# Will this change to a Trainium2 kernel pass its check?

The kernel runs 3 model parts in a row (bertl, olmo1, exaone) on the 8 cores of one Trainium2 chip. It is written with Tile and Bass and kept as a source tree under src/, which a build step joins into one file. The check builds it, runs it in the instruction-level simulator with the race detector on, and compares the outputs with a reference. The source before the change passes.

## The change

~~~diff
--- a/src/bertl/chain.py
+++ b/src/bertl/chain.py
@@ -1,4 +1,5 @@
 from src.bertl import attn, inp, mlp, norm, out, qkv
+from src.bertl.config import FT, KT
 from src.common.order import Step
 def chain(s):
     def step(name, run, cost, wait=0.0, **kw):
@@ -12,16 +13,16 @@
         step("sc1", lambda k, s: attn.scores(k, s, 1), 0.6, 0.7),
         step("own", inp.flip_own, 0.3),
         step("mix0", lambda k, s: attn.mix(k, s, 0), 1.6, 0.6),
-        step("mix1", lambda k, s: attn.mix(k, s, 1), 1.6, 3.5),
+        step("mix1", lambda k, s: attn.mix(k, s, 1), 1.6, 6.0),
         step("o", norm.project, 3.0, 0.8),
         step("ln1m", norm.ln1_mean, 0.4, 1.6),
         step("ln1v", norm.ln1_var, 0.4, 8.0),
-        step("up", mlp.up, 6.4, 0.6),
-        step("down", mlp.down, 6.4, 7.0),
+        *(step(f"up{m}", lambda k, s, m=m: mlp.up(k, s, m), 1.6, 0.6 if m == FT - 1 else 0.0, bulk=True) for m in range(FT)),
+        *(step(f"down{m}", lambda k, s, m=m: mlp.down(k, s, m), 0.8, 8.0 if m == KT - 1 else 0.0, bulk=True) for m in range(KT)),
         step("fold", norm.fold, 2.0, 1.4),
         step("ln2m", norm.ln2_mean, 0.4, 1.6),
         step("ln2v", norm.ln2_var, 0.4, 2.4),
     ]
 def tail(s):
-    return [Step(f"b.out.{s}", lambda k: out.out(k, s), 0.7, 0.0, needs=(f"b.ln2v.{s}",))]
+    return [Step(f"b.out.{s}", lambda k: out.out(k, s), 0.7, 0.0, needs=(f"b.ln2v.{s}", "o.u1.B"))]
 
--- a/src/bertl/inp.py
+++ b/src/bertl/inp.py
@@ -14,10 +14,10 @@
         out.append((t[c * OWN + HEAD : (c + 1) * OWN], tail[c]))
     return out
 def own(k):
-    x, pid = k.ins["bertl_x"], k.nc.scalar.partition_id()
-    k.nc.scalar.dma_start(out=k.sb["b.xo.B"][:], in_=x[bass.ds(pid * OWN + T, OWN), :])
-    k.nc.scalar.dma_start(out=k.sb["b.xo.A"][:HEAD, :], in_=x[bass.ds(pid * HEAD, HEAD), :])
-    k.nc.scalar.dma_start(out=k.sb["b.xo.A"][HEAD:, :], in_=x[bass.ds(pid * TAIL + CORES * HEAD, TAIL), :])
+    x, pid = k.ins["bertl_x"], k.nc.sync.partition_id()
+    k.nc.sync.dma_start(out=k.sb["b.xo.B"][:], in_=x[bass.ds(pid * OWN + T, OWN), :])
+    k.nc.sync.dma_start(out=k.sb["b.xo.A"][:HEAD, :], in_=x[bass.ds(pid * HEAD, HEAD), :])
+    k.nc.sync.dma_start(out=k.sb["b.xo.A"][HEAD:, :], in_=x[bass.ds(pid * TAIL + CORES * HEAD, TAIL), :])
 def flip(k, s):
     t, xT = k.sb[f"b.xtok.{s}"], k.sb[f"b.xT.{s}"]
     for kt in range(KT):
--- a/src/bertl/mlp.py
+++ b/src/bertl/mlp.py
@@ -2,18 +2,15 @@
 from src.common import exchange
 from src.common.types import ACT, P
 from src.common.vectors import column
-def up(k, s):
-    w, hid = k.sb["b.wup"], k.sb[f"b.hid.{s}"]
+def up(k, s, m):
+    w, hid, ps = k.sb["b.wup"], k.sb[f"b.hid.{s}"], k.bank("mlp", (CORES, OWN))
     hT = k.sb[f"b.hT.{s}"][:].rearrange("p c (k t) -> p c k t", k=KT)
-    for m in range(FT):
-        ps = k.bank("mlp", (CORES, OWN))
-        k.chain(ps[:], [(w[:, kt, m * P : (m + 1) * P], hT[:, :, kt, :]) for kt in range(KT)])
-        k.act(out=hid[:, m, :], in_=ps[:].rearrange("p c t -> p (c t)"), func=ACT.Gelu_apprx_tanh, bias=column(k, "bertl_b_up")[:, m : m + 1])
-def down(k, s):
-    w, hid = k.sb["b.wdn"], k.sb[f"b.hid.{s}"]
-    for m in range(KT):
-        ps = k.bank("mlp", (T,))
-        k.chain(ps[:], [(w[:, kt, m * P : (m + 1) * P], hid[:, kt, :]) for kt in range(FT)])
-        exchange.to_owners(k, k.sb[f"b.sendd.{s}"][:], ps[:], m, KT)
-    exchange.scatter(k, k.sb[f"b.recvd.{s}"][:], k.sb[f"b.sendd.{s}"][:], stream=s)
+    k.chain(ps[:], [(w[:, kt, m * P : (m + 1) * P], hT[:, :, kt, :]) for kt in range(KT)])
+    k.act(out=hid[:, m, :], in_=ps[:].rearrange("p c t -> p (c t)"), func=ACT.Gelu_apprx_tanh, bias=column(k, "bertl_b_up")[:, m : m + 1])
+def down(k, s, m):
+    w, hid, ps = k.sb["b.wdn"], k.sb[f"b.hid.{s}"], k.bank("mlp", (T,))
+    k.chain(ps[:], [(w[:, kt, m * P : (m + 1) * P], hid[:, kt, :]) for kt in range(FT)])
+    exchange.to_owners(k, k.sb[f"b.sendd.{s}"][:], ps[:], m, KT)
+    if m == KT - 1:
+        exchange.scatter(k, k.sb[f"b.recvd.{s}"][:], k.sb[f"b.sendd.{s}"][:], stream=s)
 
--- a/src/bertl/out.py
+++ b/src/bertl/out.py
@@ -11,8 +11,8 @@
     exchange.gather(k, buf[:, :, :], tok[:], "R p f -> S R p f", stream="out")
     dst = k.outs[0]
     if s == "B":
-        nc.scalar.dma_start(out=dst[T:, :], in_=buf[:, :, :].rearrange("c t d -> (c t) d"))
+        nc.sync.dma_start(out=dst[T:, :], in_=buf[:, :, :].rearrange("c t d -> (c t) d"))
     else:
-        nc.scalar.dma_start(out=dst[: CORES * HEAD, :].rearrange("(c t) d -> c t d", c=CORES), in_=buf[:, :HEAD, :])
-        nc.scalar.dma_start(out=dst[CORES * HEAD : T, :].rearrange("(c t) d -> c t d", c=CORES), in_=buf[:, HEAD:, :])
+        nc.sync.dma_start(out=dst[: CORES * HEAD, :].rearrange("(c t) d -> c t d", c=CORES), in_=buf[:, :HEAD, :])
+        nc.sync.dma_start(out=dst[CORES * HEAD : T, :].rearrange("(c t) d -> c t d", c=CORES), in_=buf[:, HEAD:, :])
 
--- a/src/bertl/plan.py
+++ b/src/bertl/plan.py
@@ -5,8 +5,8 @@
     out = [
         Buf("b.wqkv", (3, KT, P), BF, "start", both("b.v")),
         Buf("b.wo", (KT, KT * P), BF, "start", both("b.o")),
-        Buf("b.wup", (KT, FT * P), BF, "start", both("b.up")),
-        Buf("b.wdn", (FT, KT * P), BF, "start", both("b.down")),
+        Buf("b.wup", (KT, FT * P), BF, "start", both(f"b.up{FT - 1}")),
+        Buf("b.wdn", (FT, KT * P), BF, "start", both(f"b.down{KT - 1}")),
     ]
     for s in "AB":
         def add(name, free, dtype, first, last, rows=P):
@@ -26,16 +26,16 @@
         add("st", (6, 4), F32, "sc0", "sc1")
         add("mix", (T,), BF, "mix0", "o")
         add("recvm", (CORES, OWN), BF, "mix1", "o")
-        add("sendd", (CORES, KT * OWN), BF, "down", "fold")
-        add("recvd", (CORES, KT * OWN), BF, "down", "fold")
+        add("sendd", (CORES, KT * OWN), BF, "down0", "fold")
+        add("recvd", (CORES, KT * OWN), BF, f"down{KT - 1}", "fold")
         add("h", (KT, OWN), F32, "ln1v", "ln2m")
         add("c", (KT, OWN), F32, "ln1m", "ln2v")
         add("sq", (KT, OWN), BF, "ln1m", "ln2v")
         add("sums", (3, OWN), F32, "o", "ln2v")
-        add("hb", (KT * OWN,), BF, "ln1v", "up")
-        add("hT", (CORES, KT * OWN), BF, "ln1v", "up")
-        add("hid", (FT, T), BF, "up", "down")
-        add("y", (KT, OWN), BF, "ln2v", "o.fold." + s)
+        add("hb", (KT * OWN,), BF, "ln1v", f"up{FT - 1}")
+        add("hT", (CORES, KT * OWN), BF, "ln1v", f"up{FT - 1}")
+        add("hid", (FT, T), BF, "up0", f"down{KT - 1}")
+        out.append(Buf(f"b.y.{s}", (KT, OWN), BF, f"b.ln2v.{s}", (f"o.fold.{s}", f"b.out.{s}")))
         add("ytok", (KT * P,), BF, "out", "out", OWN)
     return out
 
--- a/src/common/exchange.py
+++ b/src/common/exchange.py
@@ -1,12 +1,15 @@
 from src.common.types import CORES, GROUP
+def send(k, dst, src, stream, **pattern):
+    if k.sent is not None:
+        k.tc.hold_ready_signals(GROUP, k.sent, stream=stream)
+    with k.tc.collective(replica_groups=GROUP, shared_outs=[dst], sems=1, stream=stream) as cc:
+        inc = cc.remote_dma_broadcast_einops(dst, src, remote_sem=cc.sems[0], **pattern)
+        k.sent = cc.last_trigger.ins
+        cc.wait_inc(cc.sems[0], inc, acquire=[dst])
 def gather(k, dst, src, pattern="R p f -> S p R f", stream=None):
-    with k.tc.collective(replica_groups=GROUP, shared_outs=[dst], sems=1, stream=stream) as cc:
-        inc = cc.remote_dma_broadcast_einops(dst, src, remote_sem=cc.sems[0], repeat=pattern)
-        cc.wait_inc(cc.sems[0], inc, acquire=[dst])
+    send(k, dst, src, stream, repeat=pattern)
 def scatter(k, dst, src, pattern="R p S f -> S p R f", stream=None):
-    with k.tc.collective(replica_groups=GROUP, shared_outs=[dst], sems=1, stream=stream) as cc:
-        inc = cc.remote_dma_broadcast_einops(dst, src, remote_sem=cc.sems[0], rearrange=pattern)
-        cc.wait_inc(cc.sems[0], inc, acquire=[dst])
+    send(k, dst, src, stream, rearrange=pattern)
 def to_owners(k, send, ps, m, kts):
     view = send.rearrange("p c (m t) -> p c m t", m=kts)
     k.copy(view[:, :, m, :], ps.rearrange("p (c t) -> p c t", c=CORES))
--- a/src/common/kit.py
+++ b/src/common/kit.py
@@ -6,10 +6,9 @@
     def __init__(self, tc, ins, outs, arena, banks):
         self.tc, self.nc, self.ins, self.outs = tc, tc.nc, ins, outs
         self.sb, self.banks, self.turn, self.first = arena, banks, 0, None
-        self.pid_v = self.nc.vector.partition_id()
         self.stream = Stream(self)
         self.held = {}
-        self.table = None
+        self.table = self.sent = None
     def bank(self, use, free, dtype=F32, rows=P):
         return self.banks.get(use, free, dtype, rows)
     def mm(self, out, lhsT, rhs, start, stop):
--- a/src/common/order.py
+++ b/src/common/order.py
@@ -1,5 +1,7 @@
-from dataclasses import dataclass, field
+from dataclasses import dataclass
 from concourse import mybir
+SHORT = 1.3
+SLACK = 0.4
 @dataclass
 class Step:
     name: str
@@ -7,7 +9,7 @@
     cost: float = 0.0
     wait: float = 0.0
     needs: tuple = ()
-    loads: list = field(default_factory=list)
+    bulk: bool = False
     start: float = 0.0
 def weave(chains, fillers=()):
     now, done, out = 0.0, {}, []
@@ -18,10 +20,18 @@
         can = []
         for n, c in enumerate(lists):
             if at[n] < len(c) and all(x in done for x in c[at[n]].needs):
-                ready = max([free[n]] + [done[x] for x in c[at[n]].needs])
-                can.append((max(ready, now), -left[n][at[n]], n))
-        now, _, n = min(can)
-        s = lists[n][at[n]]
+                s = c[at[n]]
+                ready = max([now, free[n]] + [done[x] for x in s.needs])
+                can.append((s.bulk or s.cost > SHORT or n >= len(chains), -left[n][at[n]], ready, n, s))
+        can.sort(key=lambda x: x[:2])
+        due = 1e9
+        for _, _, ready, n, s in can:
+            if ready <= now and (s.bulk or now + s.cost <= due + SLACK):
+                break
+            due = min(due, ready)
+        else:
+            now = min(x[2] for x in can if x[2] > now)
+            continue
         s.start, now = now, now + s.cost
         done[s.name] = free[n] = now + s.wait
         at[n] += 1
--- a/src/common/vectors.py
+++ b/src/common/vectors.py
@@ -9,7 +9,7 @@
     for n in names:
         v = k.ins[n]
         count = v.shape[0] // P
-        nc.scalar.dma_start(out=rows[at : at + count, :], in_=v.rearrange("(k p) -> k p", p=P))
+        nc.gpsimd.dma_start(out=rows[at : at + count, :], in_=v.rearrange("(k p) -> k p", p=P))
         k.vectors[n] = (at, count)
         at += count
     assert at <= P
--- a/src/exaone/load.py
+++ b/src/exaone/load.py
@@ -18,9 +18,9 @@
 def tables(k):
     nc, ins = k.nc, k.ins
     for i, n in enumerate(("g_qn", "g_kn")):
-        nc.scalar.dma_start(out=k.sb["e.gainh"][:, i, :], in_=ins[f"exaone_{n}"][:].partition_broadcast(B))
+        nc.gpsimd.dma_start(out=k.sb["e.gainh"][:, i, :], in_=ins[f"exaone_{n}"][:].partition_broadcast(B))
     for i, n in enumerate(("cos", "sin")):
-        nc.scalar.dma_start(out=k.sb["e.turn"][:, i, :], in_=ins[f"exaone_{n}"][0, :].partition_broadcast(B))
+        nc.gpsimd.dma_start(out=k.sb["e.turn"][:, i, :], in_=ins[f"exaone_{n}"][0, :].partition_broadcast(B))
     gain, h = k.sb["e.gain"], k.sb["e.gainh"]
     nc.gpsimd.tensor_copy(out=gain[:, :G, :], in_=h[:, 0:1, :].broadcast_to([B, G, HD]))
     nc.gpsimd.tensor_copy(out=gain[:, G:, :], in_=h[:, 1:, :])
--- a/src/exaone/out.py
+++ b/src/exaone/out.py
@@ -16,5 +16,5 @@
         for kt in range(8):
             k.flip(tr[:, kt * P : (kt + 1) * P], y2[:, half * 8 + kt, :])
         k.copy(tok[:, half * 8 * P : (half + 1) * 8 * P], tr[:])
-    k.nc.scalar.dma_start(out=k.outs[2][:, :], in_=tok[:])
+    k.nc.sync.dma_start(out=k.outs[2][:, :], in_=tok[:])
 
--- a/src/olmo1/chain.py
+++ b/src/olmo1/chain.py
@@ -23,8 +23,8 @@
     steps += [step(f"sc{h}", at(attn.scores, h), "sc", needs=sees(f"k{h}")) for h in range(HEADS)]
     steps += [step(f"mix{h}", at(attn.mix, h), "mix", needs=sees("v")) for h in range(HEADS)]
     steps += [step("o", oproj.oproj), step("fold", norm.fold), step("lnm", norm.ln_mean), step("lnv", norm.ln_var)]
-    steps += [step(f"{n}{m}", at(run, m), "gu") for m in range(FT) for n, run in (("g", mlp.gate), ("u", mlp.up))]
-    steps += [step(f"down{m}", at(mlp.down, m), "down", wait=(3.5, 12.0)[n] if m == KT - 1 else None) for m in range(KT)]
+    steps += [step(f"{n}{m}", at(run, m), "gu", bulk=True) for m in range(FT) for n, run in (("g", mlp.gate), ("u", mlp.up))]
+    steps += [step(f"down{m}", at(mlp.down, m), "down", wait=(3.5, 12.0)[n] if m == KT - 1 else None, bulk=True) for m in range(KT)]
     return steps + [step("out", out.out)]
 def tail(s):
     return [Step(f"o.tok.{s}", lambda k: out.tokens(k, s), COST["tok"]["AB".index(s)], needs=(f"o.out.{s}",))]
--- a/src/olmo1/load.py
+++ b/src/olmo1/load.py
@@ -16,7 +16,7 @@
     t = k.sb["o.rtok"]
     for i, n in enumerate(("cos", "sin")):
         src = k.ins[f"olmo1_{n}"].rearrange("(i p) e -> p i e", p=P)
-        k.nc.scalar.dma_start(out=t[:, :, i, :64], in_=src)
+        k.nc.gpsimd.dma_start(out=t[:, :, i, :64], in_=src)
 def tables(k):
     nc, t = k.nc, k.sb["o.rtok"]
     nc.vector.tensor_copy(out=t[:, :, :, 64:], in_=t[:, :, :, :64])
--- a/src/olmo1/out.py
+++ b/src/olmo1/out.py
@@ -17,5 +17,5 @@
     buf = nc.dram_tensor(f"y1_{s}", [CORES, own, KT * P], BF)
     exchange.gather(k, buf[:, :, :], tok[:], "R p f -> S R p f", stream="out")
     at = FIRST[s]
-    nc.scalar.dma_start(out=k.outs[1][at : at + TOKENS[s], :], in_=buf[:, :, :].rearrange("c t d -> (c t) d"))
+    nc.sync.dma_start(out=k.outs[1][at : at + TOKENS[s], :], in_=buf[:, :, :].rearrange("c t d -> (c t) d"))
 
--- a/src/schedule.py
+++ b/src/schedule.py
@@ -10,10 +10,10 @@
     "b.k.B": (3,),
     "b.o.B": (0, "o.fetch", "e.tables"),
     "b.o.A": (0, "e.kraw"),
-    "b.up.B": (2, "o.foldq"),
-    "b.up.A": (3, "o.foldk"),
-    "b.down.B": (3, "o.foldv"),
-    "b.down.A": (1,),
+    "b.up0.B": (2, "o.foldq"),
+    "b.up0.A": (3, "o.foldk"),
+    "b.down0.B": (3, "o.foldv"),
+    "b.down0.A": (1,),
     "o.q0.A": (2,),
     "o.q0.B": (2,),
     "o.sc0.B": (0, "e.wqkv"),
~~~

## Review

This first look lists the files under src/ in order to see which files decide memory placement, step order, collectives and queues. Which files exist there?

~~~text
$ wc -l src/*
    1 src/NAME
   24 src/bertl/attn.py
   26 src/bertl/chain.py
   12 src/bertl/config.py
   32 src/bertl/inp.py
   12 src/bertl/load.py
   18 src/bertl/mlp.py
   42 src/bertl/norm.py
   17 src/bertl/out.py
   40 src/bertl/plan.py
   18 src/bertl/qkv.py
  206 src/build.py
   72 src/common/arena.py
   23 src/common/consts.py
   18 src/common/exchange.py
    4 src/common/gated.py
   41 src/common/kit.py
   25 src/common/norms.py
   32 src/common/order.py
    2 src/common/reduce.py
   11 src/common/softmax.py
   14 src/common/stream.py
   17 src/common/types.py
   27 src/common/vectors.py
   49 src/exaone/attn.py
   10 src/exaone/cache.py
   21 src/exaone/chain.py
   14 src/exaone/config.py
   31 src/exaone/load.py
   17 src/exaone/mlp.py
   25 src/exaone/oproj.py
   19 src/exaone/out.py
   50 src/exaone/plan.py
   28 src/exaone/qkv.py
   18 src/main.py
   24 src/olmo1/attn.py
   32 src/olmo1/chain.py
   11 src/olmo1/config.py
    9 src/olmo1/fold.py
   32 src/olmo1/load.py
   24 src/olmo1/mlp.py
   34 src/olmo1/norm.py
   10 src/olmo1/oproj.py
   20 src/olmo1/out.py
   59 src/olmo1/plan.py
   25 src/olmo1/qkv.py
   71 src/schedule.py
 1367 total
~~~

The listing shows src/schedule.py with 71 lines, src/common/arena.py with 72 and src/common/order.py with 32. This look reads src/schedule.py. How are the steps woven, the fillers attached, and the arena and loads driven by step names?

~~~text
$ cat -n src/schedule.py | sed -n '1,71p'
1	from src.bertl import chain as b, inp as b_inp, load as b_load, plan as b_plan
2	from src.common import consts, vectors
3	from src.common.order import Step, weave
4	from src.common.types import ENG
5	from src.exaone import chain as e, load as e_load, plan as e_plan
6	from src.exaone.config import VECTORS as E_VECTORS
7	from src.olmo1 import chain as o, fold as o_fold, load as o_load, plan as o_plan
8	from src.olmo1.config import VECTORS as O_VECTORS
9	EVENTS = {
10	    "b.k.B": (3,),
11	    "b.o.B": (0, "o.fetch", "e.tables"),
12	    "b.o.A": (0, "e.kraw"),
13	    "b.up.B": (2, "o.foldq"),
14	    "b.up.A": (3, "o.foldk"),
15	    "b.down.B": (3, "o.foldv"),
16	    "b.down.A": (1,),
17	    "o.q0.A": (2,),
18	    "o.q0.B": (2,),
19	    "o.sc0.B": (0, "e.wqkv"),
20	    "o.g0.A": (0, "e.wo"),
21	    "o.g2.B": (0, "e.v"),
22	    "o.g4.B": (0, "e.wg"),
23	    "o.g6.B": (0, "e.wu"),
24	    "o.down0.B": (0, "e.wd"),
25	}
26	def begin(k):
27	    names = [f"bertl_{n}" for n in b_load.VECTORS] + [f"olmo1_{n}" for n in O_VECTORS] + [f"exaone_{n}" for n in E_VECTORS]
28	    k.at_olmo1 = 0
29	    b_load.first(k)
30	    consts.build(k)
31	    vectors.load(k, names)
32	    b_inp.own(k)
33	def steps():
34	    flips = e.flips()
35	    flips[0].needs = ("b.o.A", "b.o.B")
36	    tables = o.tables()
37	    tables[0].needs = ("b.o.B",)
38	    fillers = [tables, flips, b.tail("A"), b.tail("B"), o.tail("A"), o.tail("B")]
39	    chains = [b.chain("A") + o.chain("A") + e.chain(), b.chain("B") + o.chain("B")]
40	    chains[1].insert(1, Step("vectors", vectors.flip, 0.2, 0.4))
41	    return [Step("start", begin)] + weave(chains, fillers) + [Step("end", lambda k: None)]
42	def starts(order):
43	    out, left = {}, o_load.chunks()
44	    for s in order:
45	        n, *names = EVENTS.get(s.name, (0,))
46	        out |= dict.fromkeys([c[0] for c in left[:n]] + names, s.name)
47	        left = left[n:]
48	    assert not left
49	    return out
50	def bufs(order):
51	    start = starts(order)
52	    return consts.bufs("start", "end") + vectors.bufs("start", "end") + b_plan.bufs() + o_plan.bufs(start) + e_plan.bufs(start)
53	def event(k, name):
54	    if name.startswith("o.fold"):
55	        o_fold.fold(k, name[-1])
56	    elif name == "o.fetch":
57	        o_load.fetch_tables(k)
58	    elif name == "e.tables":
59	        e_load.tables(k)
60	    else:
61	        e_load.loads(k)[name[2:]]()
62	def run(k, order):
63	    with k.tc.manual_schedule(engines={ENG.PE, ENG.Activation}):
64	        for s in order:
65	            k.first = None
66	            s.run(k)
67	            n, *names = EVENTS.get(s.name, (0,))
68	            k.stream.gate = k.first
69	            o_load.load(k, n)
70	            for x in names:
71	                event(k, x)
~~~

src/schedule.py lines 9 to 71 show that EVENTS names place loads, folds and buffer starts, and that PE and Activation run in manual order at line 63. This look reads src/common/arena.py. How are byte ranges assigned from first and last step names, and is the last name the maximum in the woven order?

~~~text
$ cat -n src/common/arena.py | sed -n '1,72p'
1	from dataclasses import dataclass
2	from src.common.types import BF, F32, P, SIZE, prod
3	LIMIT = 204 * 1024
4	BANK = 2048
5	BANKS = dict(
6	    sc=(0, 1, 2),
7	    tr=(3, 4),
8	    mm=(5, 6),
9	    st=(7,),
10	    mlp=(0, 1, 5, 6),
11	    ex=(2, 3),
12	)
13	@dataclass
14	class Buf:
15	    name: str
16	    free: tuple
17	    dtype: object
18	    first: object
19	    last: object
20	    rows: int = P
21	    @property
22	    def bytes(self):
23	        return -(-prod(self.free) * SIZE[self.dtype] // 64) * 64
24	def both(step):
25	    return f"{step}.A", f"{step}.B"
26	def place(bufs, steps):
27	    when = {s: i for i, s in enumerate(steps)}
28	    at = lambda x: [when[s] for s in ((x,) if isinstance(x, str) else x)]
29	    span = {b.name: (min(at(b.first)), max(at(b.last))) for b in bufs}
30	    assert len(span) == len(bufs), "a name is used twice"
31	    assert all(lo <= hi for lo, hi in span.values()), [n for n, (lo, hi) in span.items() if lo > hi]
32	    length = lambda b: span[b.name][1] - span[b.name][0]
33	    orders = (
34	        lambda b: (span[b.name][0], -b.bytes),
35	        lambda b: (-b.bytes * length(b), span[b.name][0]),
36	        lambda b: (-b.bytes, span[b.name][0]),
37	        lambda b: (-length(b), span[b.name][0]),
38	    )
39	    return min((fill(sorted(bufs, key=o), span) for o in orders), key=lambda x: x[0] > LIMIT)
40	def fill(bufs, span):
41	    done, out, top = [], {}, 0
42	    for b in bufs:
43	        lo, hi = span[b.name]
44	        at = 0
45	        for start, end in sorted((out[o.name], out[o.name] + o.bytes) for o in done if span[o.name][0] <= hi and lo <= span[o.name][1]):
46	            if at + b.bytes <= start:
47	                break
48	            at = max(at, end)
49	        out[b.name] = at
50	        top = max(top, at + b.bytes)
51	        done.append(b)
52	    return top, out
53	class Arena:
54	    def __init__(self, pool, bufs, steps):
55	        self.pool, self.bufs = pool, {b.name: b for b in bufs}
56	        (top, self.at), self.tiles = place(bufs, steps), {}
57	        assert top <= LIMIT, f"the plan takes {top} bytes"
58	    def __getitem__(self, name):
59	        if name not in self.tiles:
60	            b = self.bufs[name]
61	            self.tiles[name] = self.pool.tile([b.rows, *b.free], b.dtype, name=name.replace(".", "_"), offset=self.at[name])
62	        return self.tiles[name]
63	class Banks:
64	    def __init__(self, pool):
65	        self.pool, self.turn, self.count = pool, dict.fromkeys(BANKS, 0), 0
66	    def get(self, use, free, dtype=F32, rows=P):
67	        assert prod(free) * SIZE[dtype] <= BANK
68	        ring = BANKS[use]
69	        bank = ring[self.turn[use] % len(ring)]
70	        self.turn[use] += 1
71	        self.count += 1
72	        return self.pool.tile([rows, *free], dtype, name=f"{use}{bank}_{self.count}", offset=bank * BANK)
~~~

src/common/arena.py lines 26 to 52 show spans made from step positions, with overlap in both span and bytes avoided. This look reads src/common/order.py, whose weave function the change rewrites. What did the old selection guarantee and what fields did it use?

~~~text
$ cat -n src/common/order.py | sed -n '1,32p'
1	from dataclasses import dataclass, field
2	from concourse import mybir
3	@dataclass
4	class Step:
5	    name: str
6	    run: object
7	    cost: float = 0.0
8	    wait: float = 0.0
9	    needs: tuple = ()
10	    loads: list = field(default_factory=list)
11	    start: float = 0.0
12	def weave(chains, fillers=()):
13	    now, done, out = 0.0, {}, []
14	    lists = [*chains, *fillers]
15	    at, free = [0] * len(lists), [0.0] * len(lists)
16	    left = [[sum(0.5 * s.cost + 2 * s.wait for s in c[i:]) if n < len(chains) else -1.0 - n for i in range(len(c))] for n, c in enumerate(lists)]
17	    while any(i < len(c) for i, c in zip(at, lists)):
18	        can = []
19	        for n, c in enumerate(lists):
20	            if at[n] < len(c) and all(x in done for x in c[at[n]].needs):
21	                ready = max([free[n]] + [done[x] for x in c[at[n]].needs])
22	                can.append((max(ready, now), -left[n][at[n]], n))
23	        now, _, n = min(can)
24	        s = lists[n][at[n]]
25	        s.start, now = now, now + s.cost
26	        done[s.name] = free[n] = now + s.wait
27	        at[n] += 1
28	        out.append(s)
29	    return out
30	def after(tc, inst, other, sync=True):
31	    kind = mybir.DependencyClass.Sync if sync else mybir.DependencyClass.NoSync
32	    tc.add_manual_dep(inst, other.name, mybir.DependencyInfo(kind, mybir.DependencyReason.DATA), reason="order")
~~~

src/common/order.py lines 12 to 29 show the old pick by earliest ready time. The hazards are memory spans that miss a reader, DMA queue moves, and the PSUM mlp ring. What needs do the steps of src/olmo1/chain.py declare, and on which fillers?

~~~text
$ cat -n src/olmo1/chain.py | sed -n '1,32p'
1	from src.common.order import Step
2	from src.olmo1 import attn, load, mlp, norm, oproj, out, qkv
3	from src.olmo1.config import FT, HEADS, KT
4	COST = dict(
5	    hnm=(0.4, 0.4), hnv=(0.4, 0.4), q=(1.1, 3.2), v=(1.2, 3.2), sc=(0.2, 0.8), mix=(0.4, 2.0), o=(2.2, 6.4),
6	    fold=(1.2, 3.4), lnm=(0.4, 0.5), lnv=(0.5, 0.9), gu=(1.1, 3.2), down=(0.55, 1.6), out=(1.2, 3.4), tok=(1.2, 1.4),
7	)
8	WAIT = dict(
9	    hnm=(1.4, 1.6), hnv=(5.0, 8.0), q=(0.0, 0.0), k=(1.8, 2.4), v=(0.2, 0.4), sc=(1.8, 2.4), mix=(0.5, 0.8), o=(4.0, 12.0),
10	    fold=(0.8, 1.6), lnm=(1.4, 2.6), lnv=(6.0, 13.0), gu=(0.0, 0.0), down=(0.0, 0.0), out=(6.0, 2.0), tok=(0.0, 0.0),
11	)
12	def chain(s):
13	    n = "AB".index(s)
14	    def step(name, run, key=None, wait=None, **kw):
15	        key = key or name
16	        return Step(f"o.{name}.{s}", lambda k: run(k, s), COST.get(key, COST["q"])[n], WAIT[key][n] if wait is None else wait, **kw)
17	    def at(run, i):
18	        return lambda k, s: run(k, s, i)
19	    steps = [step("hnm", norm.hn_mean), step("hnv", norm.hn_var)]
20	    steps += [step(f"{x}{h}", at(qkv.turned, (x, h)), "k" if x == "k" else "q", needs=("o.tables",)) for h in range(HEADS) for x in "qk"]
21	    steps += [step("v", qkv.v)]
22	    sees = (lambda x: (f"o.{x}.A",)) if s == "B" else (lambda x: ())
23	    steps += [step(f"sc{h}", at(attn.scores, h), "sc", needs=sees(f"k{h}")) for h in range(HEADS)]
24	    steps += [step(f"mix{h}", at(attn.mix, h), "mix", needs=sees("v")) for h in range(HEADS)]
25	    steps += [step("o", oproj.oproj), step("fold", norm.fold), step("lnm", norm.ln_mean), step("lnv", norm.ln_var)]
26	    steps += [step(f"{n}{m}", at(run, m), "gu") for m in range(FT) for n, run in (("g", mlp.gate), ("u", mlp.up))]
27	    steps += [step(f"down{m}", at(mlp.down, m), "down", wait=(3.5, 12.0)[n] if m == KT - 1 else None) for m in range(KT)]
28	    return steps + [step("out", out.out)]
29	def tail(s):
30	    return [Step(f"o.tok.{s}", lambda k: out.tokens(k, s), COST["tok"]["AB".index(s)], needs=(f"o.out.{s}",))]
31	def tables():
32	    return [Step("o.tables", load.tables, 0.6, 1.4)]
~~~

This look reads src/olmo1/mlp.py. Which ring holds a tile between a gate step and its up step, and how many banks does each step take?

~~~text
$ cat -n src/olmo1/mlp.py | sed -n '1,24p'
1	from src.common import exchange, gated
2	from src.common.types import CORES, P
3	from src.olmo1.config import DCHUNK, FT, GCHUNK, KT, OWN, TOKENS
4	def half(k, s, n, m):
5	    h2 = k.sb[f"o.h2.{s}"][:].rearrange("p c (k t) -> p c k t", k=KT)
6	    if s == "A":
7	        if (n, m) == ("g", 0):
8	            exchange.side_by_side(k, k.sb["o.h2k.A"][:], k.sb["o.h2.A"][:], 4)
9	        h2 = k.sb["o.h2k.A"][:].rearrange("p k (c t) -> p c k t", c=CORES)
10	    ps, w, at = k.bank("mlp", (CORES, OWN[s])), k.sb[f"o.w{n}{m // GCHUNK}"], m % GCHUNK * P
11	    k.chain(ps[:], [(w[:, kt, at : at + P], h2[:, :, kt, :]) for kt in range(KT)])
12	    return ps[:].rearrange("p c t -> p (c t)")
13	def gate(k, s, m):
14	    k.held["o.g", s] = half(k, s, "g", m)
15	def up(k, s, m):
16	    gated.silu(k, k.sb[f"o.hid.{s}"][:, m, :], k.held.pop(("o.g", s)), half(k, s, "u", m), k.sb[f"o.t{m % 2}.{s}"][:])
17	def down(k, s, m):
18	    hid, send = k.sb[f"o.hid.{s}"], k.sb[f"o.sendd.{s}"]
19	    ps = k.bank("mlp", (TOKENS[s],))
20	    w, at = k.sb[f"o.wd{m // DCHUNK}"], m % DCHUNK * P
21	    k.chain(ps[:], [(w[:, kt, at : at + P], hid[:, kt, :]) for kt in range(FT)])
22	    exchange.to_owners(k, send[:], ps[:], m, KT)
23	    if m == KT - 1:
24	        exchange.scatter(k, k.sb[f"o.recvd.{s}"][:], send[:], stream=s)
~~~

src/olmo1/mlp.py lines 13 to 16 hold o.g from gate to up in the mlp ring (four banks). This look reads src/exaone/chain.py, which extends chain A. What are its costs, waits and needs?

~~~text
$ cat -n src/exaone/chain.py | sed -n '1,21p'
1	from src.common.order import Step
2	from src.exaone import attn, cache, mlp, oproj, out, qkv
3	from src.exaone.config import PAIRS
4	def chain():
5	    last = f"e.flip{PAIRS - 1}"
6	    return [
7	        Step("e.qkv", qkv.qkv, 3.3, 5.0),
8	        Step("e.qT", attn.queries, 0.4, 0.8),
9	        Step("e.sc", attn.scores, 4.5, 3.6, needs=(last,)),
10	        Step("e.pT", attn.flip, 0.7, 0.7),
11	        Step("e.mix", attn.mix, 5.0, 3.2),
12	        Step("e.o", oproj.oproj, 1.1, 3.0),
13	        Step("e.norm", oproj.norm, 0.4, 3.0),
14	        Step("e.gu", mlp.gate_up, 3.6, 1.4),
15	        Step("e.down", mlp.down, 1.8, 6.0),
16	        Step("e.fold", out.fold, 0.9, 0.8),
17	        Step("e.norm2", out.norm, 0.4, 2.6),
18	        Step("e.out", out.out, 1.0),
19	    ]
20	def flips():
21	    return [Step(f"e.flip{j}", lambda k, j=j: cache.flip(k, j), 0.6, 1.0) for j in range(PAIRS)]
~~~

This search lists constant definitions and every bank request in src/. What are FT, KT, HEADS and OWN, and which step functions take banks from mm, mlp or sc?

~~~text
$ grep -rnE '^[A-Z, ]+ = |k\.bank\(|banks\.get' src
src/olmo1/chain.py:4:COST = dict(
src/olmo1/chain.py:8:WAIT = dict(
src/olmo1/norm.py:4:EPS = "c.eps6"
src/olmo1/norm.py:19:        ps = k.bank("mm", (KIN, own))
src/olmo1/config.py:1:KT = 16
src/olmo1/config.py:2:KIN = 8
src/olmo1/config.py:3:HEADS = 2
src/olmo1/config.py:4:FT = 8
src/olmo1/config.py:5:FIRST = dict(A=0, B=128)
src/olmo1/config.py:6:TOKENS = dict(A=128, B=384)
src/olmo1/config.py:7:OWN = dict(A=16, B=48)
src/olmo1/config.py:8:SCALE = 0.088388348
src/olmo1/config.py:9:GCHUNK, DCHUNK = 2, 4
src/olmo1/config.py:10:SHARDS = dict(w_q=(None, 8), w_k=(None, 8), w_v=(None, 8), w_o=(8, None), w_gate=(None, 8), w_up=(None, 8), w_down=(8, None))
src/olmo1/config.py:11:VECTORS = ["g_a", "g_m"]
src/olmo1/mlp.py:10:    ps, w, at = k.bank("mlp", (CORES, OWN[s])), k.sb[f"o.w{n}{m // GCHUNK}"], m % GCHUNK * P
src/olmo1/mlp.py:19:    ps = k.bank("mlp", (TOKENS[s],))
src/olmo1/attn.py:8:        ps = k.bank("sc", (4 * P,))
src/olmo1/attn.py:16:        tr = k.bank("tr", (4, P), BF)
src/olmo1/attn.py:20:    ps = k.bank("mm", (TOKENS[s],))
src/olmo1/load.py:24:        ps = k.bank("tr", (4, P), BF)
src/olmo1/qkv.py:15:    w, flat, ps = k.sb["o.wc"], k.sb[f"o.flat.{s}"], k.bank("mm", (TOKENS[s],))
src/olmo1/qkv.py:23:        ps = k.bank("mm", (2 * P,))
src/olmo1/out.py:13:        ps = k.bank("tr", (KIN * P,), BF, own)
src/olmo1/oproj.py:7:        ps = k.bank("mlp", (TOKENS[s],))
src/main.py:8:ALL = ("core_a", "core_b", "hbm")
src/main.py:9:LAYERS = dict(bertl=BERTL, olmo1=OLMO1, exaone=EXAONE)
src/bertl/norm.py:5:EPS = "c.eps5"
src/bertl/norm.py:12:    ps = k.held["b.z", s] = k.bank("mm", (KT, OWN))
src/bertl/norm.py:30:    h, ps = k.sb[f"b.h.{s}"], k.bank("mm", (KT, OWN))
src/bertl/config.py:1:CORES = 8
src/bertl/config.py:2:KT = 8
src/bertl/config.py:3:T = 384
src/bertl/config.py:4:OWN = 48
src/bertl/config.py:5:HEAD, TAIL = 32, 16
src/bertl/config.py:6:HEADS, HD = 2, 64
src/bertl/config.py:7:FT = 4
src/bertl/config.py:8:STREAMS = "AB"
src/bertl/config.py:9:SHARDS = dict(
src/bertl/mlp.py:9:        ps = k.bank("mlp", (CORES, OWN))
(103 lines in all)
~~~

The bank list shows mlp requested in src/olmo1/oproj.py line 7. Weaving with the printed costs puts o.o.B at 57.7 after the end of o.hnv.A, between o.g4.A and o.u4.A. This look reads oproj.py. How many mlp banks does one o step of chain B request?

~~~text
$ cat -n src/olmo1/oproj.py | sed -n '1,10p'
1	from src.common import exchange
2	from src.common.types import P
3	from src.olmo1.config import HEADS, KT, TOKENS
4	def oproj(k, s):
5	    w, mix, send = k.sb["o.wo"], k.sb[f"o.mix.{s}"], k.sb[f"o.sendo.{s}"]
6	    for m in range(KT):
7	        ps = k.bank("mlp", (TOKENS[s],))
8	        k.chain(ps[:], [(w[:, h, m * P : (m + 1) * P], mix[:, h, :]) for h in range(HEADS)])
9	        exchange.to_owners(k, send[:], ps[:], m, KT)
10	    exchange.scatter(k, k.sb[f"o.recvo.{s}"][:], send[:], stream=s)
~~~

src/olmo1/oproj.py lines 6 and 7 show KT mlp requests per o step, and src/olmo1/config.py line 1 gives KT as 16. Which documentation lines say what a read of a tile does after a later tile took its offset?

~~~text
$ grep -rnE '(offset=|fixed offset|same offset|given offset|explicit offset|at an offset|own offset).*|(read|use|access)[a-z]* (of|to) a? ?(released|stale|freed) tile' docs
(library or docs, not printed)
~~~

The documentation search pointed to docs/trainium-docs/programming-models/02-tile.md lines 29 to 65, on tile offsets, and line 48 says that overlapping offsets are allowed with waits added. This look reads lines 44 to 68. What happens when an older tile is read after a newer tile on the same bytes was written?

~~~text
$ cat -n docs/trainium-docs/programming-models/02-tile.md | sed -n '44,68p'
(library or docs, not printed)
~~~

Line 48 of that page says that, with offset=, the first write to a tile waits for the last use of the tiles written before it on the same bytes. This look reads src/common/gated.py. Which engines read the held gate tile, and in which order?

~~~text
$ cat -n src/common/gated.py | sed -n '1,4p'
1	from src.common.types import ACT
2	def silu(k, out, g, u, t):
3	    k.act(out=t, in_=g, func=ACT.Silu)
4	    k.nc.vector.tensor_mul(out, t, u)
~~~

src/common/gated.py line 3 shows that k.act reads the held gate tile, so Activation is its reader, and line 4 reads the result with the up tile on vector. The question for the run is whether the held gate tile closes a cycle of waits.

## Verdict

1. The change rewrites weave (src/common/order.py) and splits the bertl MLP, so the step order changes. src/olmo1/mlp.py lines 13 to 16 hold a PSUM gate tile from g to u; only step order keeps its bank free.
2. New order, in units after o.hnv.A ends: o.v.B ends at 42.2; o.g0.A runs 42.2 to 43.3. o.mix1.B ends at 56.6 with wait 0.8; o.g4.A ends at 57.7; o.o.B, ready at 57.4 with left 132.1 against about 100, goes before o.u4.A.
3. Banks: o.g4.A holds a bank of the mlp ring (0, 1, 5, 6); o.o.B makes 16 requests on that ring, and the fourth is the bank of o.g4.A.
4. The Tile page says that, with offset=, the first write to a tile waits for the last use of the tiles written before it on the same bytes. That use is the Silu on Activation (src/common/gated.py line 3), traced in the up step. PE and Activation keep manual order (src/schedule.py line 63), so Silu stands behind Activation's share of o.o.B's copies, some of which need matmuls behind the blocked one: a cycle.
5. The y span covers b.out: the change names both o.fold and b.out as its last steps, and src/common/arena.py line 29 takes the maximum.
6. Open: the 204 KiB limit under the new order and the moved DMA queues; weighed lower.

Forecast: deadlock.

## The check

~~~text
tile_stack_bertl_olmo1_exaone.py: 45 modules, 1217 lines
E   concourse.bass_interp.DeadlockException: Deadlock detected!
E   Tile e_wg_2701 (needed by I-3747, InstRemoteWaitInc from src/common/stream.py:10) is waiting for a slot of tag 'offset=0 bytes=16384 bufs=1 align_bytes=32' of pool 'arena' (bufs=1); all of that tag's slots are held by e_kT_1014.
E   Tile sc0_144_1747 (needed by I-1748, InstMatmult from src/common/kit.py:15) is waiting for a slot of tag 'offset=0 bytes=2048 bufs=1 align_bytes=32' of pool 'banks' (bufs=1); all of that tag's slots are held by mlp0_142_1715.
E   If the tiles on a line above must be live at the same time, raise bufs= for their tag or give some of them another tag.
E   If tiles on the same bytes must be live at the same time, give one of them other bytes, for example with offset= or a larger ring window.
Core 0 deadlocked waiting for tile slot e_wg_2701 (space=SB, bytes=2097152, tag=Some("offset=0 bytes=16384 bufs=1 align_bytes=32_arena_95")) in I-3747
Core 0 deadlocked waiting for tile slot sc0_144_1747 (space=PSUM, bytes=262144, tag=Some("offset=0 bytes=2048 bufs=1 align_bytes=32_banks_98")) in I-1748
(cores stuck: [0]; every core's waits and its program are in check.log)
1 failed
~~~

## Finding the cause

The output names two waiting slots: sc0_144_1747 on bank 0 held by mlp0_142_1715, and e_wg_2701 at arena offset 0 held by e_kT_1014. The second could be a follow-on or a fault of its own. Which lines of check.log name these four tiles and the instructions that wait on them?

~~~text
$ grep -rnE 'sc0_144|mlp0_142|e_wg_2701|e_kT_1014|I-1748\b|I-3747\b' check.log
2:Core 0, ins I-1749, InstMatmult from src/common/kit.py:15 deadlocked waiting for instruction I-1748, InstMatmult from src/common/kit.py:15 to start in instruction I-1749
4:Core 0, ins I-1751, InstTensorReduce from src/common/softmax.py:4 deadlocked waiting for instruction I-1748, InstMatmult from src/common/kit.py:15 to complete in instruction I-1751
110:Core 0, ins I-1841, InstMatmult from src/common/kit.py:15 deadlocked waiting for instruction I-1748, InstMatmult from src/common/kit.py:15 to start in instruction I-1841
112:Core 0, ins I-1842, InstMatmult from src/common/kit.py:15 deadlocked waiting for instruction I-1748, InstMatmult from src/common/kit.py:15 to start in instruction I-1842
116:Core 0, ins I-1844, InstTensorReduce from src/common/softmax.py:4 deadlocked waiting for instruction I-1748, InstMatmult from src/common/kit.py:15 to start in instruction I-1844
122:Core 0, ins I-1846, InstActivation from src/common/kit.py:31 deadlocked waiting for instruction I-1748, InstMatmult from src/common/kit.py:15 to start in instruction I-1846
2330:Core 0, ins I-3748, InstNoOp from src/common/stream.py:10 deadlocked waiting for instruction I-3747, InstRemoteWaitInc from src/common/stream.py:10 to start in instruction I-3748
2333:Core 0, ins I-2703, BassTileCriticalSection from src/common/stream.py:10 deadlocked waiting for instruction I-3747, InstRemoteWaitInc from src/common/stream.py:10 to start in instruction I-2703
2335:Core 0, ins I-2705, InstRemoteWaitInc from src/common/stream.py:10 deadlocked waiting for instruction I-3747, InstRemoteWaitInc from src/common/stream.py:10 to complete in instruction I-2705
5858:Core 0, ins I-3382, InstTensorCopy from src/common/kit.py:40 deadlocked waiting for instruction I-3747, InstRemoteWaitInc from src/common/stream.py:10 to start in instruction I-3382
6672:Core 0, ins I-3474, InstTensorCopy from src/common/kit.py:37 deadlocked waiting for instruction I-3747, InstRemoteWaitInc from src/common/stream.py:10 to start in instruction I-3474
6678:Core 0, ins I-3477, InstRemoteDMABroadcastHostgenTriggerAnt from src/common/exchange.py:5 deadlocked waiting for instruction I-3747, InstRemoteWaitInc from src/common/stream.py:10 to start in instruction I-3477
6740:Core 0, ins I-3491, InstTensorCopy from src/common/kit.py:40 deadlocked waiting for instruction I-3747, InstRemoteWaitInc from src/common/stream.py:10 to start in instruction I-3491
6796:Core 0, ins I-3501, InstTensorCopy from src/common/kit.py:37 deadlocked waiting for instruction I-3747, InstRemoteWaitInc from src/common/stream.py:10 to start in instruction I-3501
7950:Core 0, ins I-3615, BassTilePoolBoundary (release boundary of pool banks) from src/main.py:14 deadlocked waiting for instruction I-1748, InstMatmult from src/common/kit.py:15 to complete in instruction I-3615
[cut]
~~~

This look reads src/common/order.py as it stands now. Where in weave can a step be made to keep the turn for the next step of its own chain?

~~~text
$ cat -n src/common/order.py | sed -n '1,44p'
1	from dataclasses import dataclass
2	from concourse import mybir
3	SHORT = 1.3
4	SLACK = 0.4
5	@dataclass
6	class Step:
7	    name: str
8	    run: object
9	    cost: float = 0.0
10	    wait: float = 0.0
11	    needs: tuple = ()
12	    bulk: bool = False
13	    start: float = 0.0
14	def weave(chains, fillers=()):
15	    now, done, out = 0.0, {}, []
16	    lists = [*chains, *fillers]
17	    at, free = [0] * len(lists), [0.0] * len(lists)
18	    left = [[sum(0.5 * s.cost + 2 * s.wait for s in c[i:]) if n < len(chains) else -1.0 - n for i in range(len(c))] for n, c in enumerate(lists)]
19	    while any(i < len(c) for i, c in zip(at, lists)):
20	        can = []
21	        for n, c in enumerate(lists):
22	            if at[n] < len(c) and all(x in done for x in c[at[n]].needs):
23	                s = c[at[n]]
24	                ready = max([now, free[n]] + [done[x] for x in s.needs])
25	                can.append((s.bulk or s.cost > SHORT or n >= len(chains), -left[n][at[n]], ready, n, s))
26	        can.sort(key=lambda x: x[:2])
27	        due = 1e9
28	        for _, _, ready, n, s in can:
29	            if ready <= now and (s.bulk or now + s.cost <= due + SLACK):
30	                break
31	            due = min(due, ready)
32	        else:
33	            now = min(x[2] for x in can if x[2] > now)
34	            continue
35	        s.start, now = now, now + s.cost
36	        done[s.name] = free[n] = now + s.wait
37	        at[n] += 1
38	        out.append(s)
39	    return out
40	def after(tc, inst, other, sync=True):
41	    kind = mybir.DependencyClass.Sync if sync else mybir.DependencyClass.NoSync
42	    tc.add_manual_dep(inst, other.name, mybir.DependencyInfo(kind, mybir.DependencyReason.DATA), reason="order")
~~~

This look reads src/olmo1/fold.py, since the event o.foldv now follows b.down0.B. Does that fold request a PSUM bank that a held b.z tile could meet?

~~~text
$ cat -n src/olmo1/fold.py | sed -n '1,9p'
1	from src.common.types import ALU
2	from src.common.vectors import column
3	from src.olmo1.config import KIN
4	def fold(k, n):
5	    gain, w, tmp = column(k, "olmo1_g_a"), k.sb[f"o.w{n}"], k.sb["o.ft"]
6	    for kt in range(KIN):
7	        lo, hi = gain[:, kt : kt + 1], gain[:, KIN + kt : KIN + kt + 1]
8	        k.nc.scalar.mul(tmp[:, kt % 2, :], w[:, kt, :], lo)
9	        k.nc.vector.scalar_tensor_tensor(out=k.sb["o.wc"][:, kt, "qkv".index(n), :], in0=w[:, KIN + kt, :], scalar=hi, in1=tmp[:, kt % 2, :], op0=ALU.mult, op1=ALU.add)
~~~

The output shows I-1748 waiting for the slot held by mlp0_142_1715, and src/olmo1/fold.py lines 5 to 9 request no bank, so o.foldv does not meet b.z. The log lines do not show who holds e_kT back; its use likely sits behind the blocked PE. Does keeping each gate step and its up step adjacent end both waits?

The message names sc0_144_1747, a score tile on bank 0, waiting for mlp0_142_1715 to be released. mlp0_142_1715 is likely the gate tile of o.g0.A, kept in k.held by src/olmo1/mlp.py line 14 until k.act reads it in the up step at line 16. The new weave in src/common/order.py sorts steps up to SHORT ahead of bulk steps, so o.sc0.B (cost 0.8) falls between o.g0.A and o.u0.A. Its sc banks are 0, 1 and 2; request 40 of the mlp ring, counted from 0, is bank 0. The matmul waits for the gate's last reader, which stands behind it in the manual order of PE and Activation. The wait of e_wg_2701 on e_kT_1014 is likely a follow-on. The weave hunk, with bulk on the gate and up steps, likely set it off.

~~~diff
--- a/src/common/order.py
+++ b/src/common/order.py
@@ -10,16 +10,17 @@
     wait: float = 0.0
     needs: tuple = ()
     bulk: bool = False
+    holds: bool = False
     start: float = 0.0
 def weave(chains, fillers=()):
-    now, done, out = 0.0, {}, []
+    now, done, out, turn = 0.0, {}, [], None
     lists = [*chains, *fillers]
     at, free = [0] * len(lists), [0.0] * len(lists)
     left = [[sum(0.5 * s.cost + 2 * s.wait for s in c[i:]) if n < len(chains) else -1.0 - n for i in range(len(c))] for n, c in enumerate(lists)]
     while any(i < len(c) for i, c in zip(at, lists)):
         can = []
         for n, c in enumerate(lists):
-            if at[n] < len(c) and all(x in done for x in c[at[n]].needs):
+            if turn in (None, n) and at[n] < len(c) and all(x in done for x in c[at[n]].needs):
                 s = c[at[n]]
                 ready = max([now, free[n]] + [done[x] for x in s.needs])
                 can.append((s.bulk or s.cost > SHORT or n >= len(chains), -left[n][at[n]], ready, n, s))
@@ -35,6 +36,7 @@
         s.start, now = now, now + s.cost
         done[s.name] = free[n] = now + s.wait
         at[n] += 1
+        turn = n if s.holds else None
         out.append(s)
     return out
 def after(tc, inst, other, sync=True):
--- a/src/olmo1/chain.py
+++ b/src/olmo1/chain.py
@@ -23,7 +23,7 @@
     steps += [step(f"sc{h}", at(attn.scores, h), "sc", needs=sees(f"k{h}")) for h in range(HEADS)]
     steps += [step(f"mix{h}", at(attn.mix, h), "mix", needs=sees("v")) for h in range(HEADS)]
     steps += [step("o", oproj.oproj), step("fold", norm.fold), step("lnm", norm.ln_mean), step("lnv", norm.ln_var)]
-    steps += [step(f"{n}{m}", at(run, m), "gu", bulk=True) for m in range(FT) for n, run in (("g", mlp.gate), ("u", mlp.up))]
+    steps += [step(f"{n}{m}", at(run, m), "gu", bulk=True, holds=n == "g") for m in range(FT) for n, run in (("g", mlp.gate), ("u", mlp.up))]
     steps += [step(f"down{m}", at(mlp.down, m), "down", wait=(3.5, 12.0)[n] if m == KT - 1 else None, bulk=True) for m in range(KT)]
     return steps + [step("out", out.out)]
 def tail(s):
~~~

The build should no longer report a cycle on bank 0, because no step can request a bank between a gate step and its up step. The wait on e_wg_2701 likely ends with it, and the check likely passes. The main remaining risk is the arena limit under the slightly shifted order.

~~~text
tile_stack_bertl_olmo1_exaone.py: 45 modules, 1219 lines
Relative error of output 0 in the simulator: 3.108e-03
Relative error of output 1 in the simulator: 5.667e-03
Relative error of output 2 in the simulator: 8.544e-03
1 passed
~~~

The fix was run again with one part left out at a time (lines of the changed kernel):
- src/common/order.py:13: needed; without it: E   TypeError: common_order__Step.__init__() got an unexpected keyword argument 'holds'
- src/common/order.py:15: needed; without it: E   UnboundLocalError: cannot access local variable 'turn' where it is not associated with a value
- src/common/order.py:22: needed; without it: E   concourse.bass_interp.DeadlockException: Deadlock detected!
- src/common/order.py:38: needed; without it: E   concourse.bass_interp.DeadlockException: Deadlock detected!
- src/olmo1/chain.py:26: needed; without it: E   concourse.bass_interp.DeadlockException: Deadlock detected!

## Why

In src/olmo1/mlp.py a gate step leaves its PSUM tile in k.held until the up step passes it to the Silu on Activation. Line 48 of 02-tile.md says that, with offset=, the first write to a tile waits for the last use of the tiles written before it on the same bytes. At the build, score tile sc0_144_1747 waited for bank 0, held by mlp0_142_1715, likely the tile of o.g0.A, whose Silu likely stood behind the score step in manual order. Keeping gate and up steps adjacent passed; without the hold on the gate steps a deadlock came back. The runs do not isolate the wait of e_wg_2701 on e_kT_1014. The original order passed without an adjacency rule, the rewritten order deadlocked, and the rewritten order with adjacent gate and up steps passed.

Read before the verdict: src/schedule.py:1-71, src/common/arena.py:1-72, src/common/order.py:1-32, src/olmo1/chain.py:1-32, src/olmo1/mlp.py:1-24, src/exaone/chain.py:1-21, src/olmo1/oproj.py:1-10, docs/trainium-docs/programming-models/02-tile.md:44-68, src/common/gated.py:1-4.
